# Will this change to a Trainium2 kernel pass its check?

The kernel runs 3 model parts in a row (bertb, ebf, cerebras) on the 8 cores of one Trainium2 chip. It is written with Tile and Bass and kept as a source tree under src/, which a build step joins into one file. The check builds it, runs it in the instruction-level simulator with the race detector on, and compares the outputs with a reference. The source before the change passes.

## The change

~~~diff
--- a/src/common/sems.py
+++ b/src/common/sems.py
@@ -14,7 +14,7 @@
     granted: object
     done: tuple
 ATT = ("sc", "mx", "nm", "rw", "rc", "st", "ex", "av", "mv")
-RX = ("mix0a", "mix0b", "mix0c", "key0", "key1", "val0", "val1", "hand", "seg2", "mix2a", "mix2b", "row2a", "row2b", "sum2a", "sum2b", "out0", "out1", "out2a", "out2b", "kv_free", "hand_free", "cer_free")
+RX = ("mix0a", "mix0b", "mix0c", "key", "val", "hand", "seg2", "mix2a", "mix2b", "row2a", "row2b", "sum2a", "sum2b", "out0", "out1", "out2a", "out2b", "kv_free", "hand_free", "cer_free")
 FIRST = ("pid", "wk", "wq", "wv", "x0", "x1", "x2", "x3", "x4", "vec", "row", "rows0", "xpad", "own", "bcast", "bcast0", "pbpad", "row1", "row2", "vec2", "xs2", "ebf_bias0", "ebf_bias1")
 def alloc(tc):
     new = tc.alloc_semaphore
--- a/src/ebf/attend.py
+++ b/src/ebf/attend.py
@@ -14,8 +14,8 @@
         k, y, t = self.k, self.y, self.k.t
         if pair:
             y.wait(k.nc.tensor, self.done["biased", 2 * pair - 1])
-        if pair in (0, 3):
-            k.nc.tensor.wait_ge(k.s.rx[f"key{pair // 3}"], 16)
+        if pair == 0:
+            k.nc.tensor.wait_ge(k.s.rx["key"], 16)
         for g in range(3):
             for h in (2 * pair, 2 * pair + 1):
                 rows = slice(64 * (h % 2), 64 * (h % 2) + 64)
@@ -58,8 +58,8 @@
         self.done["copy", h] = y.up("act", engine.copy(dst, self.turned(h))) if h % 2 else y.up("dve", engine.tensor_copy(dst, self.turned(h)))
     def product(self, h):
         k, y, t = self.k, self.y, self.k.t
-        if h in (0, 6):
-            k.nc.tensor.wait_ge(k.s.rx[f"val{h // 6}"], 16)
+        if h == 0:
+            k.nc.tensor.wait_ge(k.s.rx["val"], 16)
         y.wait(k.nc.tensor, self.done["copy", h], *([self.done["bank7"]] if h == 8 else []))
         pairs = [(t["probT"][:, h % 2, g, :], t["value_all"][:, 2 * (g % 3) + g // 3, HEAD * h : HEAD * h + HEAD]) for g in range(6)]
         self.done["product", h] = y.up("pe", accumulate(k.nc, k.arena.bank(6, 128, HEAD, HEAD * h), pairs))
--- a/src/ebf/gate.py
+++ b/src/ebf/gate.py
@@ -61,13 +61,17 @@
 def gains(k, y, scaled):
     nc, t = k.nc, k.t
     gain, bias = cols(t["vec"], column("ebf_g_s"), 12), cols(t["vec"], column("ebf_b_s"), 12)
-    y.wait(nc.vector, scaled)
-    y.wait(nc.scalar, scaled)
-    for c in range(7):
-        y.up("dve", nc.vector.tensor_scalar(t["uT"][:, c, :], t["cT"][:, c, :], gain[c], bias[c], ALU.mult, ALU.add))
-    for c in range(7, 12):
-        y.up("act", nc.scalar.activation(out=t["uT"][:, c, :], in_=t["cT"][:, c, :], func=ACT.Identity, bias=bias[c], scale=gain[c]))
-    return y.at("dve"), y.at("act")
+    for engine in (nc.vector, nc.gpsimd, nc.scalar):
+        y.wait(engine, scaled)
+    for c in range(12):
+        out, src = t["uT"][:, c, :], t["cT"][:, c, :]
+        if c < 7:
+            y.up("dve", nc.vector.tensor_scalar(out, src, gain[c], bias[c], ALU.mult, ALU.add))
+        elif c < 10:
+            y.up("pool", nc.gpsimd.tensor_scalar(out, src, gain[c], bias[c], ALU.mult, ALU.add))
+        else:
+            y.up("act", nc.scalar.activation(out=out, in_=src, func=ACT.Identity, bias=bias[c], scale=gain[c]))
+    return y.at("dve"), y.at("pool"), y.at("act")
 def edges(k, y, gained):
     t = k.t
     y.wait(k.nc.vector, *gained)
--- a/src/ebf/hand.py
+++ b/src/ebf/hand.py
@@ -4,7 +4,7 @@
 def norm_rows(k, n):
     nc, s, t = k.nc, k.s, k.t
     m, x = 32, t["y1"][0:32, :]
-    nc.gpsimd.wait_ge(s.tx, 112)
+    nc.gpsimd.wait_ge(s.tx, 80)
     nc.gpsimd.wait_ge(s.dve, n.dve)
     nc.gpsimd.wait_ge(s.act, n.act)
     exchange.gather(k, k.dram["y1_all"][:, :], x, "seg2", "R p f -> S (R p) f")
--- a/src/ebf/norm_in.py
+++ b/src/ebf/norm_in.py
@@ -2,20 +2,25 @@
 from src.common.mm import cols, halves
 from src.common.vec import column
 from src.ebf.config import EPS, LOC
-def emit(k, n):
+def emit(k, y):
     nc, s, t = k.nc, k.s, k.t
     x = t["y0b"][:]
-    nc.vector.wait_ge(s.dve, n.dve)
-    norm.stats(nc, s, n.dve, halves(x), t["stat"], LOC, 16, EPS, t["par"])
-    norm.apply(nc, s, n.dve + 4, n.pool + 1, t["xhat"][:], x, t["stat"], LOC, 16)
-    nc.tensor.wait_ge(s.dve, n.dve + 5)
+    y.wait(nc.vector, y.at("dve"))
+    norm.stats(nc, s, y.n.dve, halves(x), t["stat"], LOC, 16, EPS, t["par"])
+    norm.apply(nc, s, y.n.dve + 4, y.n.pool + 1, t["xhat"][:], x, t["stat"], LOC, 16)
+    y.add(dve=5, pool=1)
+    y.wait(nc.tensor, y.at("dve"))
     transpose.to_psum(nc, s, k.arena, t["xhat"], t["ident"], LOC, (0, 1))
-    nc.vector.wait_ge(s.pe, n.pe + 1)
-    nc.scalar.wait_ge(s.pe, n.pe + 2)
+    y.add(pe=2)
+    nc.vector.wait_ge(s.pe, y.n.pe - 1)
+    nc.scalar.wait_ge(s.pe, y.n.pe)
+    marks = []
     for out, g, b in (("haT", "ebf_g_a", "ebf_b_a"), ("hgT", "ebf_g_g", "ebf_b_g")):
         outs = [t[out][:, c, :] for c in range(6)]
         gain, bias = cols(t["vec"], column(g), 6), cols(t["vec"], column(b), 6)
         transpose.out_dve(nc, s, k.arena, outs, gain, bias, LOC, 0)
         transpose.out_act(nc, s, k.arena, outs, gain, bias, LOC, 1)
-    return n._replace(dve=n.dve + 11, pool=n.pool + 1, act=n.act + 6, pe=n.pe + 2)
+        y.add(dve=3, act=3)
+        marks.append((y.at("dve"), y.at("act")))
+    return marks
 
--- a/src/ebf/project.py
+++ b/src/ebf/project.py
@@ -2,70 +2,49 @@
 from src.common.mm import accumulate, cols, pair
 from src.common.types import ACT, ALU
 from src.common.vec import column
-from src.ebf.config import D, LOC, OWN, own
+from src.ebf.config import LOC, OWN, own
 from src.ebf.plan import B_V
-KEY_DONE = (2, 1, 3, 2, 5, 3)
-KEY_PE = (1, 2, 3, 5, 6, 7)
-VALUE_PE = (4, 8)
-def keys_values(k, n):
+def keys_values(k, y, turned):
     nc, s, t = k.nc, k.s, k.t
-    out, src = t["ha_own"][:, :, 0:OWN].rearrange("p c (g q) -> p c g q", g=3), t["haT"][:].rearrange("p c (g q) -> p c g q", g=3)
-    nc.vector.wait_ge(s.dve, n.dve - 3)
-    nc.vector.wait_ge(s.act, n.act - 3)
-    nc.vector.tensor_copy(out, src[:, :, :, 4:36]).then_inc(s.dve, 1)
     stream.arrived(nc.tensor, s, k.u["ebf_k"])
-    nc.tensor.wait_ge(s.dve, n.dve - 3)
-    nc.tensor.wait_ge(s.act, n.act - 3)
-    for half in range(2):
-        for m in range(3 * half, 3 * half + 3):
-            key(k, n, m)
-        value(k, n, half)
-    return n._replace(pe=n.pe + 8, dve=n.dve + 5, act=n.act + 4)
-def key(k, n, m):
-    nc, s, t = k.nc, k.s, k.t
+    y.wait(nc.tensor, *turned)
+    keys = []
+    for m in range(6):
+        keys.append(key(k, y, m, keys[m - 2] if m >= 2 else None))
+        if m == 0:
+            out, src = t["ha_own"][:, :, 0:OWN].rearrange("p c (g q) -> p c g q", g=3), t["haT"][:].rearrange("p c (g q) -> p c g q", g=3)
+            y.wait(nc.vector, *turned)
+            y.wait(nc.tensor, y.up("dve", nc.vector.tensor_copy(out, src[:, :, :, 4:36])))
+    stream.arrived(nc.tensor, s, k.u["ebf_v"])
+    nc.tensor.wait_ge(s.first["row1"], 48)
+    y.wait(nc.tensor, y.at("pool"))
+    return keys[4:], [value(k, y, b) for b in range(2)]
+def key(k, y, m, free):
+    nc, t = k.nc, k.t
     bias = cols(t["vec"], column("ebf_b_k"), 6)[m]
-    engine, count = (s.act, n.act) if m % 2 else (s.dve, n.dve)
-    ps, w = k.arena.bank(2 + m % 2, 128, OWN), k.u["ebf_k"].tensor
-    free = (engine, count + KEY_DONE[m - 2]) if m >= 2 else None
-    accumulate(nc, ps, [(w[:, c, 128 * m : 128 * m + 128], own(t["haT"][:, c, :])) for c in range(6)], after=free).then_inc(s.pe, 1)
-    dst = t["key_own"][:, m, :]
+    ps, w, dst = k.arena.bank(2 + m % 2, 128, OWN), k.u["ebf_k"].tensor, t["key_own"][:, m, :]
+    there = y.up("pe", accumulate(nc, ps, [(w[:, c, 128 * m : 128 * m + 128], own(t["haT"][:, c, :])) for c in range(6)], after=free))
+    y.wait(nc.scalar if m % 2 else nc.vector, there)
     if m % 2:
-        nc.scalar.wait_ge(s.pe, n.pe + KEY_PE[m])
-        nc.scalar.activation(out=dst, in_=ps, func=ACT.Identity, bias=bias).then_inc(s.act, 1)
-    else:
-        nc.vector.wait_ge(s.pe, n.pe + KEY_PE[m])
-        nc.vector.tensor_scalar(dst, ps, bias, None, ALU.add).then_inc(s.dve, 1)
-def value(k, n, b):
-    nc, s, t = k.nc, k.s, k.t
-    w = k.u["ebf_v"]
-    if b == 0:
-        stream.arrived(nc.tensor, s, w)
-        nc.tensor.wait_ge(s.first["row1"], 48)
-        nc.tensor.wait_ge(s.dve, n.dve + 1)
-        nc.tensor.wait_ge(s.pool, n.pool)
+        return y.up("act", nc.scalar.activation(out=dst, in_=ps, func=ACT.Identity, bias=bias))
+    return y.up("dve", nc.vector.tensor_scalar(dst, ps, bias, None, ALU.add))
+def value(k, y, b):
+    nc, t = k.nc, k.t
     ps, part = pair(k.arena, 6, 128)[:, b], slice(384 * b, 384 * b + 384)
     accumulate(nc, ps, [(t["ones"][:, 0:128], t["rows1"][:, B_V + 384 * b : B_V + 384 * b + 384])], stop=False)
-    accumulate(nc, ps, [(t["ha_own"][:, c, :], w.tensor[:, c, part]) for c in range(6)], start=False).then_inc(s.pe, 1)
+    there = y.up("pe", accumulate(nc, ps, [(t["ha_own"][:, c, :], k.u["ebf_v"].tensor[:, c, part]) for c in range(6)], start=False))
     dst, src = t["value_own"][:, part], pair(k.arena, 6, OWN)[:, b]
-    if b:
-        nc.scalar.wait_ge(s.pe, n.pe + VALUE_PE[b])
-        nc.scalar.copy(dst, src).then_inc(s.act, 1)
-    else:
-        nc.vector.wait_ge(s.pe, n.pe + VALUE_PE[b])
-        nc.vector.tensor_copy(dst, src).then_inc(s.dve, 1)
-def send(k, n):
-    nc, s, t = k.nc, k.s, k.t
-    nc.gpsimd.wait_ge(s.tx, 48)
+    y.wait(nc.scalar if b else nc.vector, there)
+    return y.up("act", nc.scalar.copy(dst, src)) if b else y.up("dve", nc.vector.tensor_copy(dst, src))
+def send(k, y, keys, values):
+    nc, t = k.nc, k.t
+    nc.gpsimd.wait_ge(k.s.tx, 48)
     exchange.granted(k, "kv_free")
-    for i in range(2):
-        nc.gpsimd.wait_ge(s.dve, n.dve - 2 + 2 * i)
-        nc.gpsimd.wait_ge(s.act, n.act - 3 + 2 * i)
-        part = slice(3 * i, 3 * i + 3)
-        to, mine = t["key_all"][:, :, part].rearrange("p r m q -> p r (m q)"), t["key_own"][:, part].rearrange("p m q -> p (m q)")
-        exchange.gather(k, to, mine, f"key{i}", "R p f -> S p R f")
-        nc.gpsimd.wait_ge(s.act if i else s.dve, n.act if i else n.dve - 1)
-        part = slice(384 * i, 384 * i + 384)
-        exchange.gather(k, t["value_all"][:, :, part], t["value_own"][:, part], f"val{i}", "R (g i) f -> S (R i) g f", g=6)
+    y.wait(nc.gpsimd, *keys)
+    to, mine = t["key_all"][:].rearrange("p r m q -> p r (m q)"), t["key_own"][:].rearrange("p m q -> p (m q)")
+    exchange.gather(k, to, mine, "key", "R p f -> S p R f")
+    y.wait(nc.gpsimd, *values)
+    exchange.gather(k, t["value_all"][:], t["value_own"][:], "val", "R (g i) f -> S (R i) g f", g=6)
 def queries(k, n):
     nc, s, t = k.nc, k.s, k.t
     w = k.u["ebf_q"]
--- a/src/schedule.py
+++ b/src/schedule.py
@@ -77,7 +77,7 @@
     nc.sync.wait_ge(s.tx, 48)
     upto = [u.name for u in units].index("ebf_out0") + 1
     stream.load(nc, s, units[2:upto])
-    nc.sync.wait_ge(s.rx["val1"], 16)
+    nc.sync.wait_ge(s.tx, 80)
     stream.load(nc, s, units[upto:])
     flow.run(x1_pads)
     n = norms.norm_m1(k, y.n, bertb_plan.AFTER["down", 1, 23])
@@ -99,17 +99,19 @@
     k.nc.sync.wait_ge(k.s.rx["mix0a"], 16)
     step(10, 11)
 def ebf(k, n, pid):
-    n = norm_in.emit(k, n)
-    n = ebf_project.keys_values(k, n)
-    keys = n.dve
-    ebf_project.send(k, n)
+    y = Tally(k, n)
+    h_a, h_g = norm_in.emit(k, y)
+    keys, values = ebf_project.keys_values(k, y, h_a)
+    ready = y.n.dve
+    ebf_project.send(k, y, keys, values)
+    n = y.n
     n = norms.norm_m0(k, n, bertb_plan.PE_END)
     normed = n.dve
     y = Tally(k, n)
     taps.merge(k, y, 0, 4)
     n = taps.prob_rows(k, y.n)
     rows = k.s.pool, n.pool
-    y = Tally(k, gate.up(k, n, keys, normed))
+    y = Tally(k, gate.up(k, n, ready, normed))
     scaled = gate.scale(k, y)
     y.n = ebf_project.queries(k, y.n)
     queries = y.at("act")
@@ -157,7 +159,7 @@
         n = cer_mlp.total(k, n, i)
         cer_output.send(k, n, i)
         exchange.collect(k, "out2" + "ab"[i], 1, k.s.done[1], k.t[f"y2_all{i}"])
-    exchange.leave(k, 15, output.SENDS + ebf_output.SENDS + 2)
+    exchange.leave(k, 13, output.SENDS + ebf_output.SENDS + 2)
 def store(nc, tc, pid, pairs):
     with tc.If(pid == 0):
         for out, src in pairs:
~~~

## Review

The change merges the two key and two value gathers into one each, lowers the s.tx waits in hand.py and exchange.leave and moves some gains work to the pool engine. In which order does src/schedule.py run the stages, and which waits on s.tx and s.rx stand there?

~~~text
$ cat -n src/schedule.py | sed -n '1,80p'
1	from contextlib import ExitStack
2	from src.bertb import attend_order, ffn, load, mix, norms, output, project
3	from src.bertb import plan as bertb_plan
4	from src.cerebras import attend as cer_attend
5	from src.cerebras import fold
6	from src.cerebras import load as cer_load
7	from src.cerebras import mlp as cer_mlp
8	from src.cerebras import out as cer_out
9	from src.cerebras import output as cer_output
10	from src.cerebras import plan as cer_plan
11	from src.cerebras import project as cer_project
12	from src.common import arena as A
13	from src.common import consts, exchange, sems, stream, tables, vec
14	from src.common.kernel import Kernel
15	from src.common.tally import Tally
16	from src.common.types import BF16, Counts
17	from src.ebf import attend as ebf_attend
18	from src.ebf import gate, hand, merge, mlp, norm_in, taps
19	from src.ebf import load as ebf_load
20	from src.ebf import output as ebf_output
21	from src.ebf import plan as ebf_plan
22	from src.ebf import project as ebf_project
23	def run(tc, ins, outs):
24	    nc = tc.nc
25	    with ExitStack() as stack:
26	        arena = A.Arena(nc, stack)
27	        t = consts.tensors(arena) | bertb_plan.tensors(arena) | ebf_plan.tensors(arena)
28	        early, late = t | cer_plan.early(arena), cer_plan.tensors(arena)
29	        t = early | late
30	        shapes = {"y0": [1280, 768], "y1": [768, 768], "y1_all": [256, 768], "xpad": [264, 768], "pbpad": [12, ebf_plan.PB]}
31	        dram = {name: nc.dram_tensor(f"{name}_rows", shape, BF16) for name, shape in shapes.items()}
32	        k = Kernel(nc, sems.alloc(tc), t, {}, arena, ins, dram, {})
33	        d0, d1 = k.s.done
34	        first = [x[:] for x in early.values()] + [arena.psum[:]] + [dram[x][:] for x in ("y1", "y1_all", "xpad", "pbpad")]
35	        with tc.tile_critical(name="bertb_ebf", done={(d0, 1): [dram["y0"][:]], (d0, 2): first}):
36	            first_loads(k)
37	            pid = consts.index(k)
38	            k.u.update(stream.place(arena, bertb_plan.units(ins) + ebf_plan.units(ins, dram["pbpad"], pid) + cer_plan.units(ins, pid)))
39	            first += [u.tensor[:] for u in k.u.values()]
40	            n = bertb(k, pid)
41	            n = ebf(k, n, pid)
42	        store(nc, tc, pid, [(outs[0][:, :], dram["y0"][:, :])])
43	        last = [x[:] for name, x in late.items() if name != "y2_all0"] + [t[name][:] for name in cer_plan.FROM_BEFORE]
44	        last += [u.tensor[:] for u in k.u.values() if u.name.startswith("cerebras")] + [arena.psum[:], dram["y1_all"][:]]
45	        with tc.tile_critical(name="cerebras", done={(d1, 1): [dram["y1"][:]], (d1, 2): [t["y2_all0"][:]], (d1, 3): last}):
46	            cerebras(k, n, pid)
47	        pairs = [(outs[2][128 * i : 128 * i + 128, :], t[f"y2_all{i}"][:]) for i in range(2)]
48	        store(nc, tc, pid, [(outs[1][:, :], dram["y1"][:, :])] + pairs)
49	def first_loads(k):
50	    consts.load_id(k.nc, k.s, k.t)
51	    load.first(k)
52	def bertb(k, pid):
53	    nc, s, t = k.nc, k.s, k.t
54	    n = consts.emit(nc, s, Counts(), k.arena, t)
55	    k.regs["half"] = consts.parity(k, n)
56	    early_loads(k, pid)
57	    n = project.frames(k, n)
58	    n = project.emit(k, n)
59	    n = project.half_of_b(k, n)
60	    nc.gpsimd.remote_dma_hostgen_rebase()
61	    y = Tally(k, n)
62	    queries = y.at("pool")
63	    ffn.pads(k, y)
64	    flow = ffn.Flow(k, y, y.at("pool"))
65	    mix.send_segs(k, y)
66	    mix.send_a(k)
67	    attend_order.emit(k, y, queries, flow.beside())
68	    tables.load(k, tables.GELU)
69	    flow.turn(1)
70	    mix.send_b(k)
71	    exchange.grant(k, "kv_free", pe=bertb_plan.AFTER["turn", 1, 0])
72	    x1_pads, rows1 = ffn.late_pads(k, y)
73	    load.late_sync(k)
74	    units = [u for u in k.u.values() if 0 < u.after <= ebf_plan.PE_PROJECT]
75	    stream.load(nc, s, units[:2])
76	    ebf_load.rows(k, rows1[1])
77	    nc.sync.wait_ge(s.tx, 48)
78	    upto = [u.name for u in units].index("ebf_out0") + 1
79	    stream.load(nc, s, units[2:upto])
80	    nc.sync.wait_ge(s.rx["val1"], 16)
~~~

Those lines showed bertb up to the sync wait on rx val1 at line 80, with a sync wait on s.tx of 48 at line 77 between the load of the first two units (line 75) and that of units[2:upto] (line 79). What stands in ebf and cerebras?

~~~text
$ cat -n src/schedule.py | sed -n '80,159p'
80	    nc.sync.wait_ge(s.rx["val1"], 16)
81	    stream.load(nc, s, units[upto:])
82	    flow.run(x1_pads)
83	    n = norms.norm_m1(k, y.n, bertb_plan.AFTER["down", 1, 23])
84	    return taps.select(k, n)
85	def early_loads(k, pid):
86	    early = [u for u in k.u.values() if not u.after]
87	    step = lambda lo, hi: stream.load(k.nc, k.s, early[lo:hi])
88	    step(0, 4)
89	    load.rows_sync(k)
90	    load.own_sync(k, pid)
91	    step(4, 6)
92	    vec.load(k.nc, k.s, k.ins, k.t["vec_rows"], 0, 12)
93	    step(6, 8)
94	    vec.load(k.nc, k.s, k.ins, k.t["vec_rows"], 12, None)
95	    cer_load.columns(k, pid)
96	    load.own_last(k, pid)
97	    step(8, 10)
98	    ebf_load.position_bias(k)
99	    k.nc.sync.wait_ge(k.s.rx["mix0a"], 16)
100	    step(10, 11)
101	def ebf(k, n, pid):
102	    n = norm_in.emit(k, n)
103	    n = ebf_project.keys_values(k, n)
104	    keys = n.dve
105	    ebf_project.send(k, n)
106	    n = norms.norm_m0(k, n, bertb_plan.PE_END)
107	    normed = n.dve
108	    y = Tally(k, n)
109	    taps.merge(k, y, 0, 4)
110	    n = taps.prob_rows(k, y.n)
111	    rows = k.s.pool, n.pool
112	    y = Tally(k, gate.up(k, n, keys, normed))
113	    scaled = gate.scale(k, y)
114	    y.n = ebf_project.queries(k, y.n)
115	    queries = y.at("act")
116	    gained = gate.gains(k, y, scaled)
117	    attention = ebf_attend.Attention(k, y, rows)
118	    attention.begin(queries, scaled)
119	    taps.late_pads(k, y, gained)
120	    attention.run(gate.edges(k, y, gained))
121	    exchange.grant(k, "hand_free", dve=y.n.dve)
122	    output.send(k, y.n)
123	    y.n = cer_load.zero(k, y.n)
124	    cer_load.rows(k, y.n, pid)
125	    stream.load(k.nc, k.s, [u for u in k.u.values() if u.after > ebf_plan.PE_PROJECT])
126	    merge.project(k, y)
127	    n = merge.emit(k, y.n)
128	    n = fold.bias_column(k, n)
129	    column = n.dve
130	    n = mlp.norm_m(k, n)
131	    normed = n.dve
132	    n = fold.keys_queries(k, n, column, 3)
133	    n = mlp.turn(k, n, normed)
134	    before_up = n
135	    mlp.up(k, n, n.dve)
136	    n = fold.weights(k, n, "kq", ebf_plan.PE_NORM_M + 1)
137	    n = mlp.down(k, before_up._replace(dve=n.dve))
138	    n = hand.norm_rows(k, n)
139	    normed = n.dve
140	    n = fold.values(k, n, 1)
141	    n = hand.send(k, n, normed)
142	    n = fold.weights(k, n, "v", ebf_plan.PE_HAND + 1)
143	    exchange.grant(k, "cer_free", dve=n.dve)
144	    ebf_output.send(k, n)
145	    exchange.collect(k, "out0", output.SENDS, k.s.done[0], k.dram["y0"])
146	    exchange.close(k, n, k.s.done[0])
147	    return n
148	def cerebras(k, n, pid):
149	    n = cer_load.masks(k, n)
150	    cer_load.residual(k, pid)
151	    n = cer_project.emit(k, n)
152	    n = cer_attend.emit(k, n)
153	    n = cer_out.emit(k, n)
154	    n = cer_mlp.emit(k, n)
155	    exchange.collect(k, "out1", ebf_output.SENDS, k.s.done[1], k.dram["y1"])
156	    for i in range(2):
157	        n = cer_mlp.total(k, n, i)
158	        cer_output.send(k, n, i)
159	        exchange.collect(k, "out2" + "ab"[i], 1, k.s.done[1], k.t[f"y2_all{i}"])
~~~

The first look at src/schedule.py showed that exchange.grant gives kv_free at line 71 and that mix.send_a and mix.send_b precede it. How do gather, grant, granted, collect and leave in src/common/exchange.py count s.tx and rx?

~~~text
$ cat -n src/common/exchange.py | sed -n '1,80p'
1	from concourse import replica_groups as groups
2	N_CORE = 8
3	ARRIVED = 16
4	def scatter(k, out, in_, sem, pattern):
5	    k.nc.gpsimd.remote_dma_broadcast_einops(out, in_, remote_sem=k.s.rx[sem], local_sem=k.s.tx, rearrange=pattern)
6	def gather(k, out, in_, sem, pattern, **sizes):
7	    k.nc.gpsimd.remote_dma_broadcast_einops(out, in_, remote_sem=k.s.rx[sem], local_sem=k.s.tx, repeat=pattern, sizes=sizes or None)
8	def grant(k, sem, pe=0, dve=0):
9	    if pe:
10	        k.nc.gpsimd.wait_ge(k.s.pe, pe)
11	    if dve:
12	        k.nc.gpsimd.wait_ge(k.s.dve, dve)
13	    k.nc.gpsimd.remote_sem_update_broadcast(remote_sem=k.s.rx[sem], local_sem=k.s.granted)
14	def granted(k, sem):
15	    k.nc.gpsimd.wait_ge(k.s.rx[sem], ARRIVED)
16	def arms(k):
17	    for arm in k.nc.gpsimd.switch_core_id(n=128):
18	        rank = arm.logical % N_CORE
19	        phys = groups.logical_to_physical_core_id(arm.logical - rank)
20	        to = type(arm.pa).from_phys(phys)
21	        mask = groups.get_dma_mask_from_physical(arm.pa.phys, phys)
22	        def send(out, in_, sem):
23	            k.nc.gpsimd.remote_dma(
24	                out_ap=out, in_ap=in_, remote_sem=k.s.rx[sem], local_sem=k.s.sent, pid=to.pnc, routing_id=to.rid, dma_engine_mask=mask
25	            )
26	        yield rank, send
27	def collect(k, sem, count, done, buffer):
28	    k.nc.gpsimd.clobber_nop([k.nc.gpsimd.lower_ap(buffer[:])])
29	    for arm in k.nc.gpsimd.switch_core_id(n=128):
30	        if arm.logical % N_CORE == 0:
31	            k.nc.gpsimd.wait_ge(k.s.rx[sem], count * sum(engines(r) for r in range(N_CORE)))
32	    k.nc.gpsimd.nop().then_inc(done, 1)
33	def close(k, n, done):
34	    for sem, count in ((k.s.pe, n.pe), (k.s.act, n.act), (k.s.dve, n.dve)):
35	        k.nc.gpsimd.wait_ge(sem, count)
36	    k.nc.gpsimd.nop().then_inc(done, 1)
37	def leave(k, broadcasts, sends):
38	    for arm in k.nc.gpsimd.switch_core_id(n=128):
39	        k.nc.gpsimd.wait_ge(k.s.sent, engines(arm.logical % N_CORE) * sends)
40	    k.nc.gpsimd.wait_ge(k.s.tx, ARRIVED * broadcasts)
41	    k.nc.gpsimd.wait_ge(k.s.granted, ARRIVED * 3)
42	def engines(rank):
43	    return 16 if rank < 4 else 8
~~~

The first look showed that Tally comes from src/common/tally.py and is made from k and the counts n. How do at, up, add and wait count increments, and what do they do with a tuple of marks?

~~~text
$ cat -n src/common/tally.py | sed -n '1,60p'
1	class Tally:
2	    def __init__(self, k, n):
3	        self.s, self.n = k.s, n
4	    def at(self, name):
5	        return getattr(self.s, name), getattr(self.n, name)
6	    def add(self, **counts):
7	        self.n = self.n._replace(**{name: getattr(self.n, name) + count for name, count in counts.items()})
8	    def up(self, name, op):
9	        op.then_inc(getattr(self.s, name), 1)
10	        self.add(**{name: 1})
11	        return self.at(name)
12	    def wait(self, engine, *marks):
13	        last = {}
14	        for sem, count in marks:
15	            if count > last.get(id(sem), (sem, -1))[1]:
16	                last[id(sem)] = sem, count
17	        for sem, count in last.values():
18	            engine.wait_ge(sem, count)
~~~

The exchange lines 4 to 7 showed that every scatter and gather raises s.tx and one rx; remote_dma raises s.sent and grants raise s.granted; Tally.up raises by one. Hazards named now: units loaded after s.tx 80 over bytes that rx val1 guarded; PE banks 2, 3, 6 and 7; a pool write in gains; the arrival of the merged gathers; count mismatches. At which offsets do the ebf tiles lie?

~~~text
$ cat -n src/ebf/plan.py | sed -n '1,80p'
1	from concourse import bass
2	from src.bertb import plan as before
3	from src.common import arena as A
4	from src.common.stream import Unit, by_chunks
5	from src.common.types import BF16, F32
6	from src.ebf.config import D, LOC, MID, OWN
7	def attend_flow():
8	    out = [("score", 0)]
9	    for p in range(6):
10	        out += [("product", 2 * p - 2)] * (p > 0) + [("turn", 2 * p)] + [("score", p + 1)] * (p < 5)
11	        out += [(("taps", p), ("project", 0))[p == 3]] * (p < 4) + [("product", 2 * p - 1)] * (p > 0) + [("turn", 2 * p + 1)]
12	    return out + [("product", 10), ("product", 11)]
13	PE_NORM = before.PE_END
14	PE_KEYS = PE_NORM + 2
15	PE_GATE = PE_KEYS + 8
16	PE_QUERIES = PE_GATE + 27
17	PE_ATTEND = PE_QUERIES + 6
18	ATTEND = attend_flow()
19	AFTER = {step: PE_ATTEND + i + 1 for i, step in enumerate(ATTEND)}
20	PE_PROJECT = PE_ATTEND + len(ATTEND)
21	PE_MERGE = PE_PROJECT + 9
22	PE_NORM_M = PE_MERGE + 4
23	PE_UP = PE_NORM_M + 3
24	PE_DOWN = PE_UP + 12
25	PE_HAND = PE_DOWN + 1
26	PE_END = PE_HAND + 2
27	B_V, B_MERGE, B_DOWN = 0, 768, 1536
28	PB = 1552
29	def tensors(arena):
30	    diagonals = A.table(arena, A.DIAG, A.WORK, [("dg7", [128, 12, 7, 128], BF16, 0), ("dg3", [128, 12, 3, 128], BF16, 21504)])
31	    return diagonals | A.table(
32	        arena, A.WORK, A.END,
33	        [
34	            ("rows1", [128, 2304], BF16, 0),
35	            ("mixn", [128, D], BF16, 4608),
36	            ("mixT1", [128, 6, LOC], BF16, 6144),
37	            ("aT", [128, 12, LOC], BF16, 9632),
38	            ("uT", [128, 12, LOC], BF16, 12512),
39	            ("cT", [128, 12, LOC], BF16, 15392),
40	            ("sq", [128, 12, LOC], BF16, 18272),
41	            ("mean_g", [128, LOC], F32, 21152),
42	            ("var_g", [LOC, 2], F32, 21632),
43	            ("diag_g", [LOC, LOC], F32, 27840),
44	            ("gated", [128, 12, MID], BF16, 22112),
45	            ("pairT", [128, 12, MID], BF16, 24576),
46	            ("mT", [128, 12, 128], BF16, 15392),
47	            ("ones_f", [128, 128], F32, 74592),
48	            ("prob", [128, 2, D], BF16, 29344),
49	            ("probT", [128, 2, 6, 128], BF16, 32416),
50	            ("key_all", [128, 8, 6, OWN], BF16, 35648),
51	            ("value_all", [128, 6, D], BF16, 44864),
52	            ("xhat", [LOC, D], BF16, 54080),
53	            ("haT", [128, 6, LOC], BF16, 55616),
54	            ("hgT", [128, 6, LOC], BF16, 57056),
55	            ("key_own", [128, 6, OWN], BF16, 58496),
56	            ("value_own", [OWN, D], BF16, 59648),
57	            ("qT", [128, 6, 128], BF16, 61184),
58	            ("x2", [OWN, D], BF16, 65792),
59	            ("xhat2", [OWN, D], BF16, 67328),
60	            ("h2T", [128, 6, OWN], BF16, 68864),
61	            ("hid1T", [128, 12, 128], BF16, 18464),
62	            ("y1", [OWN, D], BF16, 61184),
63	            ("hand_all", [128, 8, 6, 32], BF16, 62720),
64	            ("max_sum", [LOC, 24], F32, 28320),
65	            ("biased", [LOC, 2, D], F32, 62720),
66	            ("sel", [LOC, 128], BF16, 74336),
67	            ("ha_own", [128, 6, 128], BF16, 68672),
68	            ("xhat3", [32, D], BF16, 54080),
69	            ("hand_own", [128, 6, 32], BF16, 58496),
70	        ],
71	    )
72	def units(ins, pbpad, pid):
73	    w = lambda name, c0, c1: ins[f"ebf_w_{name}"][:, c0:c1].rearrange("(k p) n -> p k n", p=128)
74	    rows = lambda name, r0, r1: ins[f"ebf_w_{name}"][r0:r1, :].rearrange("(k p) n -> p k n", p=128)
75	    def bias(b):
76	        window = lambda q: bass.AP(pbpad, pid * -32 + (736 - 256 * (2 - q) + 6 * b * PB), [[1, 40], [PB, 6], [1, D]])
77	        parts = [(slice(40 * q, 40 * q + 40), window(q)) for q in range(3)]
78	        return Unit(f"ebf_bias{b}", [LOC, 6, D], parts[0:2], AFTER[(("score", 3), ("turn", 11))[b]], parts[2])
79	    part = lambda b, done, *own: Unit(f"ebf_in{b}", [128, 6, D], by_chunks(w("in", D * b, D * b + D), 3), PE_GATE + done, (), *own)
80	    values, attended = before.PE_VEC, before.AFTER["turn", 1, 0]
~~~

The schedule lines 77 to 81 showed that stream.load takes units up to ebf_out0 before the val1 wait and the remaining ones after it. How does src/common/stream.py place units, and which waits and queues do load and arrived use?

~~~text
$ cat -n src/common/stream.py | sed -n '1,70p'
1	from typing import NamedTuple
2	from src.common.arena import BASE, N_SLOT, SLOT
3	from src.common.sems import N_LOAD
4	from src.common.types import BF16
5	class Unit(NamedTuple):
6	    name: str
7	    shape: list
8	    halves: list
9	    done: int
10	    third: tuple = ()
11	    own: tuple = ()
12	def by_chunks(source, k):
13	    rows = slice(None)
14	    return [((rows, slice(0, k)), source[:, 0:k]), ((rows, slice(k, None)), source[:, k:])]
15	class Placed(NamedTuple):
16	    name: str
17	    tensor: object
18	    number: int
19	    halves: list
20	    after: int
21	    third: tuple
22	def place(arena, units):
23	    out, ring = {}, []
24	    for u, unit in enumerate(units):
25	        assert len(unit.halves) == 2, unit.name
26	        offset, after = unit.own or (BASE + len(ring) % N_SLOT * SLOT, ring[-N_SLOT].done if len(ring) >= N_SLOT else 0)
27	        ring += [] if unit.own else [unit]
28	        out[unit.name] = Placed(unit.name, arena.place(unit.name, unit.shape, BF16, offset), u, unit.halves, after, unit.third)
29	    return out
30	def load(nc, s, units):
31	    for p in units:
32	        if p.after:
33	            nc.sync.wait_ge(s.pe, p.after)
34	        if p.number >= N_LOAD:
35	            nc.sync.wait_ge(s.load[p.number % N_LOAD], 32 * (p.number // N_LOAD))
36	        for index, source in p.halves:
37	            nc.sync.dma_start(out=p.tensor[index], in_=source).then_inc(s.load[p.number % N_LOAD], 16)
38	        if p.third:
39	            nc.sync.dma_start(out=p.tensor[p.third[0]], in_=p.third[1]).then_inc(s.first[p.name], 16)
40	def arrived(engine, s, p):
41	    engine.wait_ge(s.load[p.number % N_LOAD], 32 * (p.number // N_LOAD + 1))
42	    if p.third:
43	        engine.wait_ge(s.first[p.name], 16)
~~~

The src/ebf/norm_in.py text in the change calls transpose.to_psum, out_dve, out_act, norm.stats and norm.apply. Where are these defined and what do they wait on and raise in src/common?

~~~text
$ grep -rnE 'def |then_inc|wait_ge|for ' src/common
src/common/mm.py:1:def accumulate(nc, out, pairs, start=True, stop=True, after=None):
src/common/mm.py:2:    for i, (lhsT, rhs) in enumerate(pairs):
src/common/mm.py:7:def warm(k, bank, n):
src/common/mm.py:8:    for _ in range(n):
src/common/mm.py:10:def pair(arena, bank, m):
src/common/mm.py:12:def halves(ap):
src/common/mm.py:14:def cols(vec, first, n):
src/common/mm.py:15:    return [vec[:, first + i : first + i + 1] for i in range(n)]
src/common/transpose.py:2:def to_psum(nc, s, arena, x, ident, m, banks):
src/common/transpose.py:3:    for k in range(6):
src/common/transpose.py:6:            op.then_inc(s.pe, 1)
src/common/transpose.py:7:def out_dve(nc, s, arena, outs, gain, bias, m, bank):
src/common/transpose.py:8:    for k in range(3):
src/common/transpose.py:9:        nc.vector.tensor_scalar(outs[k], arena.bank16(bank, 128, m, m * k), gain[k], bias[k], ALU.mult, ALU.add).then_inc(s.dve, 1)
src/common/transpose.py:10:def out_act(nc, s, arena, outs, gain, bias, m, bank):
src/common/transpose.py:11:    for k in range(3, 6):
src/common/transpose.py:12:        nc.scalar.activation(out=outs[k], in_=arena.bank16(bank, 128, m, m * (k - 3)), func=ACT.Identity, bias=bias[k], scale=gain[k]).then_inc(s.act, 1)
src/common/norm.py:4:def stats(nc, s, dve, x, stat, m, base, eps, par):
src/common/norm.py:6:    for i in range(2):
src/common/norm.py:7:        nc.vector.bn_stats(out=st[:, i, :], in_=x[:, i, :]).then_inc(s.dve, 1)
src/common/norm.py:8:    nc.vector.wait_ge(s.dve, dve + 2)
src/common/norm.py:9:    nc.vector.bn_aggr(out=stat[0:m, base + MEAN : base + VAR + 1], in_=st).then_inc(s.dve, 1)
src/common/norm.py:11:def rstd(nc, s, dve, stat, m, base, eps, par):
src/common/norm.py:13:    nc.vector.wait_ge(s.dve, dve)
src/common/norm.py:14:    nc.vector.tensor_scalar(col(VAR), col(VAR), eps, None, ALU.add).then_inc(s.dve, 1)
src/common/norm.py:15:    nc.gpsimd.wait_ge(s.dve, dve + 1)
src/common/norm.py:16:    nc.gpsimd.tensor_tensor(col(RSTD), col(VAR), par[0:m, 4:5], ALU.pow).then_inc(s.pool, 1)
src/common/norm.py:17:def shift_op(nc, s, pool, stat, m, base):
src/common/norm.py:19:    nc.gpsimd.wait_ge(s.pool, pool)
src/common/norm.py:20:    nc.gpsimd.tensor_scalar(col(SHIFT), col(MEAN), col(RSTD), -1.0, ALU.mult, ALU.mult).then_inc(s.pool, 1)
src/common/norm.py:21:def apply(nc, s, dve, pool, out, x, stat, m, base):
src/common/norm.py:23:    nc.vector.wait_ge(s.dve, dve)
src/common/norm.py:24:    nc.vector.wait_ge(s.pool, pool)
src/common/norm.py:25:    nc.vector.tensor_scalar(out, x, col(MEAN), col(RSTD), ALU.subtract, ALU.mult).then_inc(s.dve, 1)
src/common/norm.py:26:def normalize(nc, s, out, x, stat, m, base):
src/common/norm.py:28:    nc.scalar.activation(out=out, in_=x, func=ACT.Identity, bias=col(SHIFT), scale=col(RSTD)).then_inc(s.act, 1)
src/common/arena.py:13:    def __init__(self, nc, stack):
src/common/arena.py:18:    def place(self, name, shape, dtype, offset):
src/common/arena.py:21:    def bank(self, b, rows, cols, lo=0, row0=0):
src/common/arena.py:23:    def bank16(self, b, rows, cols, lo=0):
(150 lines in all)
~~~

The schedule showed taps.select, taps.merge, taps.prob_rows and taps.late_pads around the changed steps, the last one taking gained. What do these functions of src/ebf/taps.py wait on, in particular with a three-part gained?

~~~text
$ cat -n src/ebf/taps.py | sed -n '1,80p'
1	from src.common.types import ALU
2	from src.common.vec import column
3	from src.ebf.config import LOC, OWN, own
4	from src.ebf.plan import PE_GATE
5	def query_bias(k, y):
6	    b_q = k.t["vec"][:, column("ebf_b_q") : column("ebf_b_q") + 6]
7	    y.wait(k.nc.vector, y.at("dve"))
8	    y.up("dve", k.nc.vector.tensor_scalar(b_q, b_q, 0.125, None, ALU.mult))
9	def gate(k, y, lo, hi):
10	    diagonals(k, y, "dg7", column("ebf_taps"), 7, range(lo, hi))
11	def merge(k, y, lo, hi):
12	    if lo == 0:
13	        mid = k.t["vec"][:, column("ebf_merge_taps") + 12 : column("ebf_merge_taps") + 24]
14	        y.wait(k.nc.vector, y.up("dve", k.nc.vector.tensor_scalar(mid, mid, 1.0, None, ALU.add)))
15	    diagonals(k, y, "dg3", column("ebf_merge_taps"), 3, range(lo, hi))
16	def select(k, n):
17	    k.nc.gpsimd.memset(k.t["ones_f"][:], 1.0).then_inc(k.s.pool, 1)
18	    for name, first in (("sel", OWN), ("ha_own", OWN), ("qT", LOC)):
19	        k.nc.gpsimd.memset(k.t[name][..., first:], 0.0).then_inc(k.s.pool, 1)
20	    k.nc.gpsimd.wait_ge(k.s.pool, n.pool + 4)
21	    k.nc.gpsimd.tensor_copy(k.t["sel"][:, 0:OWN].rearrange("p (g q) -> p g q", g=3), own(k.t["ident"][0:LOC, 0:LOC])).then_inc(k.s.pool, 1)
22	    return n._replace(pool=n.pool + 5)
23	def prob_rows(k, n):
24	    k.nc.gpsimd.wait_ge(k.s.pool, n.pool)
25	    k.nc.gpsimd.wait_ge(k.s.pe, PE_GATE + 12)
26	    k.nc.gpsimd.memset(k.t["prob"][96:128], 0.0).then_inc(k.s.pool, 1)
27	    k.nc.gpsimd.wait_ge(k.s.pool, n.pool + 1)
28	    return n._replace(pool=n.pool + 1)
29	def late_pads(k, y, gained):
30	    y.wait(k.nc.gpsimd, *gained)
31	    for name in ("mT", "hid1T"):
32	        y.up("pool", k.nc.gpsimd.memset(k.t[name][:, :, OWN:], 0.0))
33	def diagonals(k, y, out, first, taps, chunks):
34	    t, shape = k.t, [128, taps, 128]
35	    for c in chunks:
36	        tap = t["vec"][:, first + c : first + c + 12 * (taps - 1) + 1 : 12]
37	        eye = t["ident"][:].unsqueeze(1).broadcast_to(shape)
38	        y.up("dve", k.nc.vector.tensor_tensor(t[out][:, c], eye, tap.unsqueeze(2).broadcast_to(shape), ALU.mult))
~~~

The marks check out so far: keys[4] is the fourth and keys[5] the third new dve or act count, and the marks of haT equal the old minus 3. Stream lines 26 to 39 showed ring units waiting on the pe count of the slot's last user. Which units lie past ebf_out0 and which of them have their own place?

~~~text
$ cat -n src/ebf/plan.py | sed -n '79,125p'
79	    part = lambda b, done, *own: Unit(f"ebf_in{b}", [128, 6, D], by_chunks(w("in", D * b, D * b + D), 3), PE_GATE + done, (), *own)
80	    values, attended = before.PE_VEC, before.AFTER["turn", 1, 0]
81	    out = [
82	        Unit("ebf_k", [128, 6, D], by_chunks(w("k", 0, D), 3), PE_KEYS + 7),
83	        part(2, 6, (A.WORK + 15392, values)),
84	        part(3, 12, (A.WORK + 24608, values)),
85	        Unit("ebf_v", [128, 6, D], by_chunks(w("v", 0, D), 3), PE_GATE, (), (A.WORK + 4608, attended)),
86	        bias(0), part(0, 19), part(1, 26),
87	        Unit("ebf_q", [128, 6, D], by_chunks(w("q", 0, D), 3), PE_ATTEND),
88	        bias(1),
89	    ]
90	    for b in range(2):
91	        out.append(Unit(f"ebf_out{b}", [128, 6, D], by_chunks(rows("out", D * b, D * b + D), 3), PE_PROJECT + 3))
92	    out.append(Unit("ebf_o", [128, 6, D], by_chunks(w("o", 0, D), 3), PE_MERGE))
93	    for b in range(2):
94	        out.append(Unit(f"ebf_merge{b}", [128, 6, D], by_chunks(rows("merge", D * b, D * b + D), 3), PE_NORM_M))
95	    for b in range(2):
96	        out.append(Unit(f"ebf_up{b}", [128, 6, D], by_chunks(w("mup", D * b, D * b + D), 3), PE_UP + 6 * b + 6))
97	    for b in range(2):
98	        out.append(Unit(f"ebf_down{b}", [128, 6, D], by_chunks(rows("mdown", D * b, D * b + D), 3), PE_HAND))
99	    return out
~~~

The grep showed arena.place and the two bank functions by line only. What are BASE, SLOT, N_SLOT, WORK, DIAG and END in src/common/arena.py, and how are tiles placed?

~~~text
$ cat -n src/common/arena.py | sed -n '1,45p'
1	from src.common.types import BF16, F32, U8
2	BASE = 16512
3	SLOT = 9216
4	N_SLOT = 11
5	CONST = BASE + N_SLOT * SLOT
6	CONST_BYTES = 4096
7	DIAG = CONST + CONST_BYTES
8	DIAG_BYTES = 30720
9	WORK = DIAG + DIAG_BYTES
10	END = 229344
11	BANK = 512
12	class Arena:
13	    def __init__(self, nc, stack):
14	        self.nc = nc
15	        stack.enter_context(nc.sbuf_tensor("slab", [128, END - BASE], U8))
16	        self.psum = nc.alloc_psum_tensor("psum", [128, 8 * BANK], F32)
17	        self.psum16 = self.psum[:].bitcast(BF16)
18	    def place(self, name, shape, dtype, offset):
19	        assert BASE <= offset and offset % 32 == 0, (name, offset)
20	        return self.nc.alloc_sbuf_tensor_at(name, shape, dtype, offset=offset)
21	    def bank(self, b, rows, cols, lo=0, row0=0):
22	        return self.psum[row0 : row0 + rows, b * BANK + lo : b * BANK + lo + cols]
23	    def bank16(self, b, rows, cols, lo=0):
24	        return self.psum16[0:rows, 2 * b * BANK + lo : 2 * b * BANK + lo + cols]
25	def table(arena, base, limit, rows):
26	    out = {}
27	    for name, shape, dtype, offset in rows:
28	        size = 4 if dtype == F32 else 2
29	        for n in shape[1:]:
30	            size *= n
31	        assert base + offset + size <= limit, (name, base + offset + size, limit)
32	        out[name] = arena.place(name, shape, dtype, base + offset)
33	    return out
~~~

The change lowers the s.tx wait of hand.py before the seg2 gather from 112 to 80. What do norm_rows and send of src/ebf/hand.py write over the old send tiles, and under which waits?

~~~text
$ cat -n src/ebf/hand.py | sed -n '1,40p'
1	from src.common import exchange, norm
2	from src.common.mm import halves, warm
3	from src.ebf.config import EPS
4	def norm_rows(k, n):
5	    nc, s, t = k.nc, k.s, k.t
6	    m, x = 32, t["y1"][0:32, :]
7	    nc.gpsimd.wait_ge(s.tx, 112)
8	    nc.gpsimd.wait_ge(s.dve, n.dve)
9	    nc.gpsimd.wait_ge(s.act, n.act)
10	    exchange.gather(k, k.dram["y1_all"][:, :], x, "seg2", "R p f -> S (R p) f")
11	    nc.vector.wait_ge(s.dve, n.dve)
12	    nc.vector.wait_ge(s.act, n.act)
13	    norm.stats(nc, s, n.dve, halves(x), t["stat"], m, 0, EPS, t["par"])
14	    norm.apply(nc, s, n.dve + 4, n.pool + 1, t["xhat3"][:], x, t["stat"], m, 0)
15	    return n._replace(dve=n.dve + 5, pool=n.pool + 1)
16	def send(k, n, dve):
17	    nc, s, t = k.nc, k.s, k.t
18	    m = 32
19	    nc.tensor.wait_ge(s.dve, dve)
20	    for c in range(6):
21	        op = nc.tensor.transpose(k.arena.bank16(0, 128, m, m * c), t["xhat3"][:, 128 * c : 128 * c + 128], t["ident"][0:m, 0:m])
22	    op.then_inc(s.pe, 1)
23	    warm(k, 2, 14)
24	    nc.vector.wait_ge(s.pe, n.pe + 1)
25	    nc.vector.tensor_copy(t["hand_own"][:].rearrange("p c q -> p (c q)"), k.arena.bank16(0, 128, 6 * m)).then_inc(s.dve, 1)
26	    exchange.granted(k, "hand_free")
27	    nc.gpsimd.wait_ge(s.dve, n.dve + 1)
28	    to, mine = t["hand_all"][:].rearrange("p r c q -> p r (c q)"), t["hand_own"][:].rearrange("p c q -> p (c q)")
29	    exchange.gather(k, to, mine, "hand", "R p f -> S p R f")
30	    return n._replace(dve=n.dve + 1, pe=n.pe + 1)
~~~

The schedule showed the mix sends ahead of the key gather. Which exchange calls in src/bertb/mix.py precede the key gather, so that s.tx stands at 48 before it?

~~~text
$ grep -rnE 'gather|scatter|remote|\.tx|"mix0|send_|range' src/bertb/mix.py
4:def send_segs(k, y):
8:    segs = windows(t["mixa"], 0, 40).rearrange("p (g r) q -> p g r q", g=3)
9:    read = y.up("pool", nc.gpsimd.tensor_copy(t["send"][0:64, :, 64:].rearrange("p r (g q) -> p g r q", g=3), segs))
12:    scatter(k, slice(0, 128), slice(64, LOC), "mix0a")
13:def send_a(k):
15:    scatter(k, slice(0, 64), slice(0, 64), "mix0b")
16:def send_b(k):
18:    scatter(k, slice(64, 128), slice(0, 64), "mix0c")
19:def scatter(k, rows, cols, sem):
20:    exchange.scatter(k, k.t["recv"][rows, :, cols], k.t["send"][rows, :, cols], sem, "R p S f -> S p R f")
~~~

The last lines showed three mix scatters (mix0a, mix0b, mix0c) ahead of the key gather, so s.tx stands at 3 x 16 = 48 before it. The descriptor limit of the larger gathers is not read and stays open. Does the check agree that the counts, slots and marks hold?

## Verdict

1. The change makes one key and one value gather of four, computes both value halves after six keys, gives gains chunks 7 to 9 to gpsimd, and makes sync wait on s.tx 80 where it waited on rx val1.
2. s.tx: three mix scatters give 48, two gathers give 80; hand.py line 7 and sync wait for 80, and no seg2 gather starts before hand.py line 7 passes. hand_own over key_own (both offset 58496) stays behind it through norm.apply's pool wait.
3. Units after the wait are guarded by stream.load's pe counts; ebf_k's slot is released at PE_KEYS+7, and key 5 now raises PE_KEYS+6. val1 guarded no byte of these ring slots.
4. Key marks: dve +4 and act +3 cover k0 to k5; values +5 and +4. Banks 2 and 3 are freed by keys[m-2]; banks 6 and 7 keep their waits, and ha_own is awaited after key 0.
5. Receives: kv_free still precedes both sends; PE waits on key at pair 0 and on val at head 0, each on the full gather.
6. gains: gpsimd waits on scaled; edges and late_pads wait on all three marks. Pool counts travel in y.n.
7. Deadlock: the sync wait needs this core's key and value sends, which stand behind the kv_free grants (granted at schedule.py line 71); the weights they use are loaded before it.
8. Open: the descriptor limit for the larger gathers was not read; likely harmless, since the rows are 1152 and 1536 bytes and seg2 sends 1536. The weightiest risk is the val1 swap, and it holds.

Forecast: passes.

## The check

~~~text
tile_stack_bertb_ebf_cerebras.py: 49 modules, 2308 lines
Relative error of output 0 in the simulator: 3.541e-03
Relative error of output 1 in the simulator: 5.656e-03
Relative error of output 2 in the simulator: 6.472e-03
1 passed
~~~

## What the pass rests on

The check passed, which matches the verdict; the open descriptor limit did not stop the build. The new pool mark returned by gains is the new order between gpsimd and the vector engine. Does the kernel fail when that mark is dropped, with all three engines still doing the same work?

The pool mark that gains returns makes edges wait on the vector engine until gpsimd has written chunks 7 to 9 of uT. Edges then reads and rewrites the first and last four columns of all twelve chunks. The attention.begin steps between them bring no vector wait on a later pool count. Without the mark nothing orders the gpsimd writes of uT with the vector accesses in edges, and the race detector should report a data race on uT.

~~~diff
--- a/src/ebf/gate.py
+++ b/src/ebf/gate.py
@@ -71,7 +71,7 @@
             y.up("pool", nc.gpsimd.tensor_scalar(out, src, gain[c], bias[c], ALU.mult, ALU.add))
         else:
             y.up("act", nc.scalar.activation(out=out, in_=src, func=ACT.Identity, bias=bias[c], scale=gain[c]))
-    return y.at("dve"), y.at("pool"), y.at("act")
+    return y.at("dve"), y.at("act")
 def edges(k, y, gained):
     t = k.t
     y.wait(k.nc.vector, *gained)
~~~

Data race: the race detector should raise RaceCondition on uT in src/ebf/gate.py, between the gpsimd tensor_scalar of gains for a chunk from 7 to 9 and the vector tensor_scalar of edges.

~~~text
tile_stack_bertb_ebf_cerebras.py: 49 modules, 2308 lines
E   concourse.bass_interp.WorkerRaceCondition: Worker process crashed during simulation: 1 (exit code 1), 2 (exit code 1), 3 (exit code 1), 4 (exit code 1), 5 (exit code 1), 6 (exit code 1), 7 (exit code 1), 8 (exit code 1)
E   Worker 1 raised bass_rust.RaceCondition: Single-core race (core 0)
E   WRITE(timed_kernel/mT_147) without proper synchronization with prior op READ(timed_kernel/cT_140) which is Pool instruction #43, but this WRITE is only synchronized with Pool instructions through #42.
E   Prior Instruction I-2445 :  PL TensorScalarPtr wait:S[dve]>=102 out=[dt.bfloat16@timed_kernel/uT_139_set+840:[[1440, 128], [1, 120]]] in=[dt.bfloat16@timed_kernel/cT_140_set+840:[[1440, 128], [1, 120]], dt.float32@timed_kernel/vec_97_set+135:[[384, 128], [1, 1]], dt.float32@timed_kernel/vec_97_set+147:[[384, 128], [1, 1]]] op0=AluOpType.mult reverse0=False op1=AluOpType.add reverse1=False apply_transpose=False is_tensor_scalar_addr=False is_scalar_tensor_tensor=False is_tensor_tensor_scan=False negate_second_output=False  update:S[pool]++1 layer=timed_kernel
E   Current Instruction I-2474 :  PL Memset wait:S[act]>=118 out=[dt.bfloat16@timed_kernel/mT_147_set+96:[[1536, 128], [128, 12], [1, 32]]] mode=Const constant=0  update:S[pool]++1 layer=timed_kernel
E   Prior READ AP: PhysicalAccessPattern(ap=[[1440, 128], [1, 120]], offset=840, dtype=dt.bfloat16, dynamic_ap_info=None, memref='timed_kernel/cT_140', memsetref='timed_kernel/cT_140_set', shape_register=None, bass_ap=None)
E   Current WRITE AP: PhysicalAccessPattern(ap=[[1536, 128], [128, 12], [1, 32]], offset=96, dtype=dt.bfloat16, dynamic_ap_info=None, memref='timed_kernel/mT_147', memsetref='timed_kernel/mT_147_set', shape_register=None, bass_ap=None)
E   Shadow view of prior READ:1433
E   Shadow view of current WRITE:1473
E   Prior Instruction Traceback:
E     File "test_sim_stack_bertb_ebf_cerebras.py", line 1161, in test_tile_stack_bertb_ebf_cerebras
E       _rtest()
E     File "test_sim_stack_bertb_ebf_cerebras.py", line 867, in test_tile_stack_bertb_ebf_cerebras
E       _ret = tile_stack_bertb_ebf_cerebras_kernel(tc, ins, outs)
E     File "src/main.py:15, in tile_stack_bertb_ebf_cerebras_kernel
E       schedule__run(tc, ins, outs)
E     File "src/schedule.py:41, in schedule__run
E       n = schedule__ebf(k, n, pid)
E     File "src/schedule.py:118, in schedule__ebf
E       gained = ebf_gate__gains(k, y, scaled)
E     File "src/ebf/gate.py:71, in ebf_gate__gains
E       y.up("pool", nc.gpsimd.tensor_scalar(out, src, gain[c], bias[c], common_types__ALU.mult, common_types__ALU.add))
E   Current Instruction Traceback:
E     File "test_sim_stack_bertb_ebf_cerebras.py", line 1161, in test_tile_stack_bertb_ebf_cerebras
E       _rtest()
E     File "test_sim_stack_bertb_ebf_cerebras.py", line 867, in test_tile_stack_bertb_ebf_cerebras
E       _ret = tile_stack_bertb_ebf_cerebras_kernel(tc, ins, outs)
E     File "src/main.py:15, in tile_stack_bertb_ebf_cerebras_kernel
E       schedule__run(tc, ins, outs)
E     File "src/schedule.py:41, in schedule__run
E       n = schedule__ebf(k, n, pid)
E     File "src/schedule.py:121, in schedule__ebf
E       ebf_taps__late_pads(k, y, gained)
E     File "src/ebf/taps.py:32, in ebf_taps__late_pads
E       y.up("pool", k.nc.gpsimd.memset(k.t[name][:, :, ebf_config__OWN:], 0.0))
E   caused by RuntimeError: in instruction I-2474: OpDebugInfo(OpDebugInfoData { op_name: None, tensorizer_id: None, filename: Some("tile_stack_bertb_ebf_cerebras.py"), lineno: Some(901), bass_funcname: Some("ebf_taps__late_pads"), kernel_name: Some("test_tile_stack_bertb_ebf_cerebras:timed_kernel"), 
E   (The other workers' errors are in this exception's `raised`, and on stderr.)
1 failed
~~~

## Why

The changed kernel passed. In src/ebf/gate.py, gains now raises s.pool for uT chunks 7 to 9 and returns that mark beside those of dve and act; late_pads in src/ebf/taps.py and edges wait on all three. Dropping the pool mark gave a RaceCondition: the gpsimd memset of mT, placed at the same offset 15392 as cT, was not synchronized with the gpsimd read of cT in gains. The runs do not isolate the merged gathers, the s.tx counts of 80 or the wait in edges.

The forecast of that run looked at uT and edges and passed over late_pads, whose memset raced with a read on its own engine.

In these versions, the memset of mT held when it waited on a mark from each engine reading cT in gains, and failed when gpsimd's own mark was missing.

Read before the verdict: src/schedule.py:1-80, src/schedule.py:80-159, src/common/exchange.py:1-80, src/common/tally.py:1-60, src/ebf/plan.py:1-80, src/common/stream.py:1-70, src/ebf/taps.py:1-80, src/ebf/plan.py:79-125, src/common/arena.py:1-45, src/ebf/hand.py:1-40.
